# Will this change to a Trainium2 kernel pass its check?

The kernel runs 3 model parts in a row (gemma, jetmoe, whisper) on the 8 cores of one Trainium2 chip. It is written with Tile and Bass and kept as a source tree under src/, which a build step joins into one file. The check builds it, runs it in the instruction-level simulator with the race detector on, and compares the outputs with a reference. The source before the change passes.

## The change

~~~diff
--- /dev/null
+++ b/src/common/pipeline.py
@@ -0,0 +1,42 @@
+from src.common.kernel import ALU
+from src.common.order import mm
+def held(tiles):
+    return [getattr(t, "tile", t) for t in tiles]
+class Semaphores:
+    def __init__(self, tc, name, sets):
+        self.sets = [[tc.alloc_semaphore(f"{name}{n}{part}") for part in ("a", "b", "act", "out")] for n in range(sets)]
+        self.turns = 0
+    def next(self):
+        n, use = self.turns % len(self.sets), self.turns // len(self.sets) + 1
+        self.turns += 1
+        return (*self.sets[n], use)
+def group(k, out, pairs, sem):
+    pairs = list(pairs)
+    for n, (lhsT, rhs) in enumerate(pairs):
+        last = k.nc.tensor.matmul(out, lhsT, rhs, start=n == 0, stop=n == len(pairs) - 1)
+    last.then_inc(sem, 1)
+    return len(pairs)
+def gated(k, sems, gate, up, func, act, out, tiles):
+    nc = k.nc
+    a, b, acted, done, use = sems.next()
+    with k.tc.tile_critical(name="gated", done={(done, 1): held(tiles)}):
+        n = group(k, *gate, a) + group(k, *up, b)
+        nc.scalar.wait_ge(a, use)
+        nc.scalar.activation(act, gate[0], func).then_inc(acted, 1)
+        nc.vector.wait_ge(acted, use)
+        nc.vector.wait_ge(b, use)
+        nc.vector.tensor_tensor(out, act, up[0], ALU.mult).then_inc(done, 1)
+    yield mm(n, gate[0].shape[-1])
+def copied(k, sems, ps, pairs, out, tiles):
+    nc = k.nc
+    a, _, _, done, use = sems.next()
+    with k.tc.tile_critical(name="copied", done={(done, 1): held(tiles)}):
+        n = group(k, ps, pairs, a)
+        if sems.turns % 2:
+            nc.scalar.wait_ge(a, use)
+            nc.scalar.copy(out, ps).then_inc(done, 1)
+        else:
+            nc.vector.wait_ge(a, use)
+            nc.vector.tensor_copy(out, ps).then_inc(done, 1)
+    yield mm(n, ps.shape[-1])
+
--- a/src/common/stream.py
+++ b/src/common/stream.py
@@ -1,41 +1,58 @@
 from src.common.arena import width
 SEMAPHORES = 12
 PACKET = 13000
+class Place:
+    def __init__(self, name, shape, dtype, sources):
+        self.name, self.shape, self.dtype, self.sources = name, shape, dtype, sources
+        self.tile, self.span, self.released = None, None, False
+    def __getitem__(self, index):
+        assert self.tile is not None, f"{self.name} is used before the ring has room for it"
+        return self.tile[index]
 class Stream:
     def __init__(self, tc, arena, span):
         self.tc, self.nc, self.arena = tc, tc.nc, arena
         self.base, self.size = arena.spans[span]
         self.cursor, self.turn = 0, 0
+        self.waiting, self.live = [], []
         self.sems = [tc.alloc_semaphore(f"stream{n}") for n in range(SEMAPHORES)]
     def room(self, name, shape, dtype):
-        t = self._next(name, shape, dtype)
-        self.nc.vector.memset(t[0:1, 0, 0:1], 0.0)
-        return t
-    def _take(self, shape, dtype):
-        need = width(dtype)
-        for n in shape[1:]:
-            need *= n
-        need = (need + 63) // 64 * 64
-        if self.cursor + need > self.size:
-            self.cursor = 0
-        self.cursor += need
-        return self.base + self.cursor - need
-    def _next(self, name, shape, dtype):
-        return self.arena.raw(name, shape, dtype, self._take(shape, dtype))
+        return self.load(name, shape, dtype)
     def load(self, name, shape, dtype, *sources):
-        t = self._next(name, shape, dtype)
+        place = Place(name, shape, dtype, sources)
+        self.waiting.append(place)
+        return place
+    def release(self, *places):
+        for p in places:
+            p.released = True
+        self.live = [p for p in self.live if not p.released]
+        self.go_on()
+    def go_on(self):
+        while self.waiting:
+            place = self.waiting[0]
+            need = width(place.dtype)
+            for n in place.shape[1:]:
+                need *= n
+            need = (need + 63) // 64 * 64
+            at = self.cursor if self.cursor + need <= self.size else 0
+            if any(at < p.span[1] and p.span[0] < at + need for p in self.live):
+                return
+            self.cursor = at + need
+            place.span = (at, at + need)
+            place.tile = self.arena.raw(place.name, place.shape, place.dtype, self.base + at)
+            self.live.append(self.waiting.pop(0))
+            if place.sources:
+                self._start(place)
+    def _start(self, place):
+        t, done, n = place.tile, {}, 0
         sem = self.sems[self.turn % len(self.sems)]
         self.turn += 1
-        done = {}
         with self.tc.tile_critical(name="stream", done=done):
-            n = 0
-            for s in sources:
-                out, in_ = (s[0](t), s[1]) if isinstance(s, tuple) else (t[: shape[0]], s)
-                for a, b in self._pieces(in_, dtype):
+            for s in place.sources:
+                out, in_ = (s[0](t), s[1]) if isinstance(s, tuple) else (t[: place.shape[0]], s)
+                for a, b in self._pieces(in_, place.dtype):
                     self.nc.sync.dma_start(out=out[:, a:b], in_=in_[:, a:b]).then_inc(sem, 16)
                     n += 1
             done[(sem, 16 * n)] = [t]
-        return t
     @staticmethod
     def _pieces(source, dtype):
         rows = source.shape[1]
--- a/src/gemma/ffn.py
+++ b/src/gemma/ffn.py
@@ -1,15 +1,18 @@
 from src.common.arena import BF16, F32
-from src.common.kernel import ACT, ALU
-from src.common.order import mm
+from src.common.kernel import ACT
+from src.common.pipeline import copied, gated
 from src.common.rows import moving
 from src.gemma.config import D, FT, KT, TOK
 CHUNK = 384
-def to_rows(k, innerT, weight, i, send, columns):
+def to_rows(k, sems, innerT, weight, i, send, columns, last=False):
     for n in range(columns.start, columns.stop, CHUNK):
         ps = k.acc([128, CHUNK])
         blocks = [weight(f, n) for f in range(innerT.shape[1])]
-        yield from k.steps(ps[:], ((innerT[:, f, i * 128 : (i + 1) * 128], w) for f, w in enumerate(blocks)), CHUNK, 9)
-        k.evac(send[:, n - columns.start : n - columns.start + CHUNK], ps[:])
+        pairs = [(innerT[:, f, i * 128 : (i + 1) * 128], w) for f, (w, _) in enumerate(blocks)]
+        tiles = [innerT, ps, send, blocks[0][1]]
+        yield from copied(k, sems, ps[:], pairs, send[:, n - columns.start : n - columns.start + CHUNK], tiles)
+        if last:
+            k.stream.release(blocks[0][1])
 def load_hidden(k):
     blocks = []
     for b in range(3):
@@ -22,19 +25,14 @@
 def load_down(k):
     src = k.ins["gemma_w_down"].rearrange("(f p) d -> p f d", p=128)
     blocks = [k.stream.load("g_down", [128, FT, CHUNK], BF16, src[:, :, n : n + CHUNK]) for n in range(0, D, CHUNK)]
-    return lambda f, n: blocks[n // CHUNK][:, f, :]
-def hidden(k, hT, blocks, fs, tiles, hid):
-    nc, n = k.nc, 128 * len(tiles)
+    return lambda f, n: (blocks[n // CHUNK][:, f, :], blocks[n // CHUNK])
+def hidden(k, sems, hT, blocks, fs, tiles, hid):
+    n = 128 * len(tiles)
     at = slice(tiles.start * 128, tiles.stop * 128)
     for f in fs:
         b, j = divmod(f, 3)
-        cut = slice(j * 128, j * 128 + 128)
-        banks = []
-        for w in blocks[b]:
-            ps = k.acc([128, TOK])
-            yield from k.steps(ps[:, 0:n], ((w[:, kt, cut], moving(hT, kt, tiles)) for kt in range(KT)), n)
-            banks.append(ps)
+        g, u = k.acc([128, TOK]), k.acc([128, TOK])
+        product = [(ps[:, 0:n], [(w[:, kt, j * 128 : j * 128 + 128], moving(hT, kt, tiles)) for kt in range(KT)]) for ps, w in zip((g, u), blocks[b])]
         t = k.place("g_gelu", [128, TOK], F32, at=2048 * (f % 2))
-        nc.scalar.activation(t[:, 0:n], banks[0][:, 0:n], ACT.Gelu_apprx_tanh)
-        nc.vector.tensor_tensor(hid[:, f, at], t[:, 0:n], banks[1][:, 0:n], ALU.mult)
+        yield from gated(k, sems, *product, ACT.Gelu_apprx_tanh, t[:, 0:n], hid[:, f, at], [hT, *blocks[b], g, u, t, hid])
 
--- a/src/gemma/layer.py
+++ b/src/gemma/layer.py
@@ -1,5 +1,6 @@
 from src.common.arena import BF16
 from src.common.order import Event
+from src.common.pipeline import Semaphores
 from src.gemma import attention, ffn, front, qkv, stages
 from src.gemma.config import BLOCKS, D, FT, KT, TT
 SCATTERED, GATHERED = 8000, 6000
@@ -14,6 +15,7 @@
         self.send = [k.place("send", [128, D], BF16, at=4608 * (i % 2)) for i in range(8)]
         self.recv = [k.place("recv", [128, D], BF16, at=4608 * (i % 4)) for i in range(8)]
         self.hT = k.place("g_hT", [128, TT, 8, 288], BF16)
+        self.copies = Semaphores(k.tc, "copy", 3)
         self.ready = [Event() for _ in range(TT)]
         self.done = [Event() for _ in range(TT)]
     def load(self):
@@ -44,12 +46,13 @@
         def rows_out(i):
             attention.mix(k, p[i], self.v, f.rs, i, self.mixT)
             yield 1000
-            yield from ffn.to_rows(k, self.mixT, lambda f, n: self.wo[:, f, n : n + ffn.CHUNK], i, self.send[i], range(D))
+            yield from ffn.to_rows(k, self.copies, self.mixT, lambda f, n: (self.wo[:, f, n : n + ffn.CHUNK], self.wo), i, self.send[i], range(D))
             landed = round1.scatter(self.recv[i][:], self.send[i][:])
             k.line.spawn(self.middle(i, landed, round1), rank=1, delay=SCATTERED)
         for i in (0, 1):
             f.squares(i)
             yield from f.transpose(i, self.cols)
+            k.stream.release(f.x[i])
         f.scales(0)
         for i in (0, 1):
             yield from qkv.values(k, self.wv, f.xT[0], i, self.v)
@@ -58,21 +61,25 @@
         for i in (2, 3):
             f.squares(i)
             yield from f.transpose(i, self.cols)
+            k.stream.release(f.x[i])
         p.update(attention.weights(k, self.qT, self.kT, self.mask, (0, 1)))
         yield 600
         for i in (2, 3):
             yield from qkv.values(k, self.wv, f.xT[1], i, self.v)
+        k.stream.release(self.wv)
         f.scales(1)
         yield from rows_out(0)
         yield from rows_out(1)
         yield from qkv.fill(k, self.tabs, f.rs, 1)
         yield from group(1)
+        k.stream.release(self.wk, self.wq, *f.xT)
         yield from meanwhile(range(0, 4))
         p.update(attention.weights(k, self.qT, self.kT, self.mask, (2, 3)))
         yield 1200
         yield from meanwhile(range(4, 10))
         yield from rows_out(2)
         yield from rows_out(3)
+        k.stream.release(self.wo)
     def middle(self, i, landed, round1):
         k = self.k
         landed()
@@ -83,17 +90,18 @@
         arrivals[0]()
         k.line.fire(self.ready[i], 0)
     def inner(self):
-        args = (self.k, self.hT, self.blocks)
+        args = (self.k, self.k.gates, self.hT, self.blocks)
         yield self.ready[1]
         yield from ffn.hidden(*args, range(0, 3), range(0, 2), self.hid)
         yield self.ready[3]
-        yield from ffn.hidden(*args, range(0, 3), range(2, 4), self.hid)
-        yield from ffn.hidden(*args, range(3, FT), range(0, 4), self.hid)
+        for b in range(FT // 3):
+            yield from ffn.hidden(*args, range(3 * b, 3 * b + 3), range(0 if b else 2, 4), self.hid)
+            self.k.stream.release(*self.blocks[b])
     def outer(self, round2, after, last):
         k = self.k
         for i in range(TT):
             send, recv = self.send[4 + i], self.recv[4 + i]
-            yield from ffn.to_rows(k, self.hid, self.down, i, send, range(D))
+            yield from ffn.to_rows(k, self.copies, self.hid, self.down, i, send, range(D), i == TT - 1)
             landed = round2.scatter(recv[:], send[:])
             if i == TT - 1:
                 last()
--- a/src/jetmoe/experts.py
+++ b/src/jetmoe/experts.py
@@ -1,6 +1,7 @@
 from src.common.arena import BF16, F32
-from src.common.kernel import ACT, ALU
+from src.common.kernel import ACT
 from src.common.order import mm
+from src.common.pipeline import gated
 from src.jetmoe.config import BLOCK, CAP, D, FT, INNER, KT, SLOT_TILES
 def load(k):
     gate_up, down = [], []
@@ -15,16 +16,14 @@
         down.append(k.stream.load("m_down", [128, FT, w], BF16, src))
     return [gate_up[n : n + 2] for n in range(0, len(gate_up), 2)], down
 def hidden(k, hgT, blocks, hid, fs):
-    nc = k.nc
     for f in fs:
         b, at = divmod(f, 3)
         ps = k.acc([128, 2, CAP])
-        for n, w in enumerate(blocks[b]):
-            k.matmuls(ps[:, n, :], ((w[:, kt, at * 128 : at * 128 + 128], hgT[:, kt, :]) for kt in range(KT)))
+        product = [(ps[:, n, :], [(w[:, kt, at * 128 : at * 128 + 128], hgT[:, kt, :]) for kt in range(KT)]) for n, w in enumerate(blocks[b])]
         t = k.place("m_act", [128, CAP], F32, at=640 * (f % 2))
-        nc.scalar.activation(t[:], ps[:, 0, :], ACT.Silu)
-        nc.vector.tensor_tensor(hid[:, f, :], t[:], ps[:, 1, :], ALU.mult)
-        yield mm(2 * KT, CAP)
+        yield from gated(k, k.gates, *product, ACT.Silu, t[:], hid[:, f, :], [hgT, *blocks[b], ps, t, hid])
+        if at == 2 or f == FT - 1:
+            k.stream.release(*blocks[b])
 def shrink(k, hid, down, yT, y):
     nc = k.nc
     for n in range(KT):
@@ -33,6 +32,8 @@
         k.matmuls(ps[:], ((down[b][:, f, at * 128 : at * 128 + 128], hid[:, f, :]) for f in range(FT)))
         k.evac(yT[:, n, :], ps[:])
         yield mm(FT, CAP)
+        if at == 2 or n == KT - 1:
+            k.stream.release(down[b])
         if n % 4 == 1 and n > 4:
             yield from rows(k, yT, y, n - 5)
     yield 0, 400
--- a/src/jetmoe/layer.py
+++ b/src/jetmoe/layer.py
@@ -55,6 +55,7 @@
             if hs is not None:
                 yield from shared.back(k, hs, i - 1, self.hsT)
             hs = yield from shared.product(k, turned[i], i, self.w, self.slots)
+        k.stream.release(self.w)
         k.line.fire(self.shared, 0)
         yield 0, 1000
         yield from shared.back(k, hs, TT - 1, self.hsT)
--- a/src/schedule.py
+++ b/src/schedule.py
@@ -3,6 +3,7 @@
 from src.common.arena import BF16
 from src.common.kernel import ACT, Kernel
 from src.common.order import Event, Timeline
+from src.common.pipeline import Semaphores
 from src.gemma.config import WIDTH
 from src.gemma.layer import Gemma
 from src.jetmoe.gates import Slots
@@ -15,27 +16,29 @@
     with ExitStack() as stack:
         k = Kernel(tc, stack, sbuf_map(), ins, outs)
         k.line = Timeline()
+        k.gates = Semaphores(tc, "gate", 2)
         gemma, whisper = Gemma(k), Whisper(k)
         gemma.load_vectors()
         gemma.load()
         whisper.memory.load()
+        gemma.load_ffn()
+        moe = JetMoe(k, gemma)
+        moe.load()
+        whisper.load()
+        k.stream.go_on()
         gemma.rows.load()
         slots = Slots(k)
         whisper.load_vectors()
-        gemma.load_ffn()
+        landing = [Landing(k, f"y{n}") for n in range(2)]
         zero = k.place("c_zero", [128, WIDTH], BF16)
         k.nc.vector.memset(zero[:], 0.0)
-        landing = [Landing(k, f"y{n}") for n in range(2)]
-        for one in landing:
-            one.clear(zero)
-        moe = JetMoe(k, gemma)
-        moe.load()
-        whisper.load()
         rounds = k.exchange
         def main():
             gemma.prepare()
             yield from gemma.attend(rounds.open([*gemma.recv[0:4], gemma.hT], 8), whisper.memory.turn)
             yield from whisper.remember(gemma.cols[:, 54:57])
+            for one in landing:
+                one.clear(zero)
             k.line.spawn(slots.make(k), rank=4)
             moe.slots = slots
             whisper.prepare()
@@ -47,15 +50,15 @@
             yield from moe.main(lambda: rounds.open([*moe.recv, whisper.h_all[0]], 5))
             k.preload(ACT.Sqrt)
             yield moe.finished[0]
-            yield from whisper.main(rounds.current, moe.y1[0:64, 0, :], last_round, opened, crossing)
+            yield from whisper.main(rounds.current, moe.y1[0:64, 0, :], last_round, opened, collect)
         opened = Event()
         def last_round():
             yield moe.finished[3]
             rounds.open([*whisper.buffers, *(one.rows for one in landing)], SENDS + 2)
             k.line.fire(opened, 0)
-        def crossing():
-            for n, rows in enumerate((gemma.rows.y0, moe.y1)):
-                k.line.spawn(landing[n].collect(rounds.current, rows, outs[n]), rank=4, delay=6000 * n)
+            collect(0)
+        def collect(n):
+            k.line.spawn(landing[n].collect(rounds.current, (gemma.rows.y0, moe.y1)[n], outs[n]), rank=4)
         k.line.spawn(main(), rank=5)
         with tc.manual_schedule(engines={E.PE, E.Pool, E.Activation, E.DVE}):
             k.line.run()
--- a/src/whisper/layer.py
+++ b/src/whisper/layer.py
@@ -46,7 +46,7 @@
         ps = steps.summed(k, self.recv[n], columns)
         k.nc.vector.tensor_tensor(new, ps, new, ALU.add)
         yield 1500
-    def main(self, exchange, y1, last_round, opened, crossing):
+    def main(self, exchange, y1, last_round, opened, collect):
         k, c = self.k, self.cols
         nc = k.nc
         mask = selfattn.mask(k)
@@ -63,11 +63,11 @@
         part = steps.product(k, selfattn.pairs(k, k.mixT, self.wo), 640)
         yield from self.scattered(exchange, 0, part, 640, xs[0], self.bias["b_o"], xs[1])
         yield from self.gathered(exchange, 1, xs[1], st[1], c["g_c"], c["b_c"], ACT.Exp)
-        crossing()
         yield from cross.attend(k, k.hT, self.wcq, c, self.memory.kT, self.memory.v, exchange, self.every)
         part = steps.product(k, selfattn.pairs(k, k.mixT, self.wco), D)
         yield from self.scattered(exchange, 1, part, D, xs[1], self.bias["b_co"], xs[2])
         yield from self.gathered(exchange, 2, xs[2], st[2], c["g_m"], c["b_m"], ACT.Gelu_apprx_tanh)
+        collect(1)
         hid = ffn.hidden(k, k.hT, self.up, c["b_up"])
         part = steps.product(k, ffn.pairs(hid, self.down), D)
         yield from self.scattered(exchange, 2, part, D, xs[2], self.bias["b_down"], xs[3])
--- a/src/whisper/memory.py
+++ b/src/whisper/memory.py
@@ -22,6 +22,8 @@
                 k.nc.tensor.transpose(ps[:, j, :], self.mem[:, j, kt * 128 : kt * 128 + 128], k.consts.ident[:])
             k.evac(self.memT[:, kt, :], ps[:].rearrange("p j t -> p (j t)"))
             yield mm(RT, 128)
+        if tiles.stop == KT:
+            k.stream.release(self.mem)
     def keys(self, bias):
         k = self.k
         for m, (at, n) in enumerate(TILES):
@@ -30,6 +32,7 @@
                 k.matmuls(ps[0:n, :], ((self.w[0][:, kt, at : at + n], self.memT[:, kt, c : c + 384]) for kt in range(KT)))
                 k.nc.vector.tensor_scalar(self.kT[0:n, m, c : c + 384], ps[0:n, :], bias[0:n, m : m + 1], None, ALU.add)
                 yield mm(KT, 384)
+        k.stream.release(self.w[0])
     def values(self):
         k = self.k
         for f in range(RT):
@@ -37,4 +40,5 @@
             k.matmuls(ps[:], ((self.memT[:, kt, f * 128 : f * 128 + 128], self.w[1][:, kt, :]) for kt in range(KT)))
             k.nc.vector.tensor_tensor(self.v[:, f, :], ps[:], self.bias[:], ALU.add)
             yield mm(KT, MINE)
+        k.stream.release(self.w[1], self.memT)
 
~~~

## Review

The diff replaces Stream's immediate placement by Place objects that get a tile only when go_on finds room, and frees them by release. This look starts from the names stream and raw in the diff: which lines of src/ load into or take room from the stream, and which lines define arena.raw and the spans?

~~~text
$ grep -rnE 'stream|\.raw\(|def raw|spans|\.room\(|SEMAPHORES|alloc_semaphore|tile_critical' src
src/jetmoe/experts.py:11:            gate_up.append(k.stream.load(f"m_{name}", [128, KT, w], BF16, src))
src/jetmoe/experts.py:15:        down.append(k.stream.load("m_down", [128, FT, w], BF16, src))
src/jetmoe/shared.py:8:    return k.stream.load("s_gu", [128, KT, 2, SHARED], BF16, *w)
src/jetmoe/shared.py:10:    return k.stream.load("s_sd", [128, D], BF16, k.ins["jetmoe_w_sd"][0:128, :])
src/whisper/selfattn.py:7:    w = {n: k.stream.load(f"w_{n}", [128, KT, MINE], BF16, k.ins[f"whisper_w_{n}"].rearrange("(k p) f -> p k f", p=128)) for n in "qkv"}
src/whisper/selfattn.py:9:    o = k.stream.load(
src/whisper/cross.py:7:    q = k.stream.load("w_cq", [128, KT, MINE], BF16, k.ins["whisper_w_cq"].rearrange("(k p) f -> p k f", p=128))
src/whisper/cross.py:9:    o = k.stream.load(
src/whisper/memory.py:12:        k, s = self.k, self.k.stream
src/whisper/memory.py:15:        self.memT = s.room("memT", [128, KT, FRAMES], BF16)
src/whisper/ffn.py:5:    up = k.stream.load("w_up", [128, KT, HIDDEN], BF16, k.ins["whisper_w_up"].rearrange("(k p) f -> p k f", p=128))
src/whisper/ffn.py:6:    down = k.stream.load("w_down", [128, FT, D], BF16, k.ins["whisper_w_down"].rearrange("(f p) d -> p f d", p=128))
src/gemma/layer.py:20:        k, s = self.k, self.k.stream
src/gemma/layer.py:28:        self.front.room()
src/gemma/front.py:13:        self.x.append(self.k.stream.load("x", [128, D], BF16, self.k.ins["gemma_x"][i * 128 : (i + 1) * 128, :]))
src/gemma/front.py:15:        self.xT = [self.k.stream.room("xT", [128, KT, 256], BF16) for _ in range(2)]
src/gemma/ffn.py:19:            pair.append(k.stream.load(f"g_{name}", [128, KT, 384], BF16, src))
src/gemma/ffn.py:24:    blocks = [k.stream.load("g_down", [128, FT, CHUNK], BF16, src[:, :, n : n + CHUNK]) for n in range(0, D, CHUNK)]
src/common/arena.py:12:    def __init__(self, tc, stack, spans):
src/common/arena.py:13:        self.tc, self.spans = tc, spans
src/common/arena.py:19:        offset, size = self.spans[name]
src/common/arena.py:25:        return self.raw(name, shape, dtype, offset + at)
src/common/arena.py:26:    def raw(self, name, shape, dtype, offset):
src/common/stream.py:2:SEMAPHORES = 12
src/common/stream.py:7:        self.base, self.size = arena.spans[span]
src/common/stream.py:9:        self.sems = [tc.alloc_semaphore(f"stream{n}") for n in range(SEMAPHORES)]
src/common/stream.py:24:        return self.arena.raw(name, shape, dtype, self._take(shape, dtype))
src/common/stream.py:30:        with self.tc.tile_critical(name="stream", done=done):
src/common/kernel.py:7:from src.common.stream import Stream
src/common/kernel.py:14:    def __init__(self, tc, stack, spans, ins, outs):
src/common/kernel.py:16:        self.arena = Arena(tc, stack, spans)
src/common/kernel.py:17:        self.stream = Stream(tc, self.arena, "ring")
src/plan.py:23:def stack(spans, base, items):
src/plan.py:25:        spans[name] = (base, size)
~~~

The grep listed some of the loads called through k.stream, with arena.raw defined at src/common/arena.py:26 and the ring opened at src/common/kernel.py:17. The new Place.tile comes from arena.raw, so this look follows that line: what does arena.raw do with tiles that overlap in bytes, and does it tell the Tile scheduler about the earlier owner?

~~~text
$ cat -n src/common/arena.py | sed -n '1,50p'
1	import concourse.bass as bass
2	from concourse import mybir
3	F32 = mybir.dt.float32
4	BF16 = mybir.dt.bfloat16
5	I32 = mybir.dt.int32
6	KB = 1024
7	SBUF_BYTES = 206 * KB
8	BANK = 2 * KB
9	def width(dtype):
10	    return 2 if dtype == BF16 else 4
11	class Arena:
12	    def __init__(self, tc, stack, spans):
13	        self.tc, self.spans = tc, spans
14	        self.pool = stack.enter_context(tc.tile_pool(name="arena", bufs=1))
15	        self.banks = stack.enter_context(tc.tile_pool(name="banks", bufs=1, space=bass.MemoryType.PSUM))
16	        self.turn = {}
17	        self.count = 0
18	    def place(self, name, shape, dtype, at=0):
19	        offset, size = self.spans[name]
20	        need = width(dtype)
21	        for n in shape[1:]:
22	            need *= n
23	        assert at + need <= size, f"{name}: {at} + {need} > {size}"
24	        assert offset + size <= SBUF_BYTES, f"{name} ends at {offset + size}"
25	        return self.raw(name, shape, dtype, offset + at)
26	    def raw(self, name, shape, dtype, offset):
27	        self.count += 1
28	        full = [128, *shape[1:]]
29	        t = self.pool.tile(full, dtype, name=f"{name}_{self.count}", offset=offset)
30	        return t
31	    def bank(self, ring, shape, dtype=F32):
32	        i = self.turn.get(ring, 0)
33	        self.turn[ring] = i + 1
34	        self.count += 1
35	        return self.banks.tile([128, *shape[1:]], dtype, name=f"ps{self.count}", offset=ring[i % len(ring)] * BANK)
~~~

src/common/arena.py lines 26-30 place a tile in a pool at a fixed offset, so overlapping tiles are left to the pool; lines 31-35 give a PSUM bank in turn from a ring. The callers of gated take its banks from k.acc in the diff. This look follows src/common/kernel.py:14: which banks does acc use?

~~~text
$ cat -n src/common/kernel.py | sed -n '1,70p'
1	import concourse.bass as bass
2	from concourse import mybir
3	from src.common.arena import Arena, F32
4	from src.common.consts import Consts
5	from src.common.exchange import Exchange
6	from src.common.order import mm
7	from src.common.stream import Stream
8	ACT = mybir.ActivationFunctionType
9	ALU = mybir.AluOpType
10	class Kernel:
11	    X = mybir.AxisListType.X
12	    ds = staticmethod(bass.ds)
13	    float32 = F32
14	    def __init__(self, tc, stack, spans, ins, outs):
15	        self.tc, self.nc, self.ins, self.outs = tc, tc.nc, ins, outs
16	        self.arena = Arena(tc, stack, spans)
17	        self.stream = Stream(tc, self.arena, "ring")
18	        self.exchange = Exchange(tc)
19	        self.consts = Consts(tc.nc, self.arena)
20	        self.pool_id = tc.nc.gpsimd.partition_id()
21	        self.flip = 0
22	    def place(self, name, shape, dtype, at=0):
23	        return self.arena.place(name, shape, dtype, at)
24	    def acc(self, shape, dtype=F32, ring=(0, 1, 2, 3)):
25	        return self.arena.bank(ring, shape, dtype)
26	    def fold(self, shape):
27	        return self.arena.bank((4,) if self.line.idle else (4, 5), shape, F32)
28	    def tr(self, shape, dtype=mybir.dt.bfloat16, ring=(6, 7)):
29	        return self.arena.bank(ring, shape, dtype)
30	    def evac(self, out, in_):
31	        self.flip += 1
32	        if self.flip % 2:
33	            self.nc.scalar.copy(out, in_)
34	        else:
35	            self.nc.vector.tensor_copy(out, in_)
36	    def matmuls(self, out, pairs):
37	        pairs = list(pairs)
38	        for n, (lhsT, rhs) in enumerate(pairs):
39	            self.nc.tensor.matmul(out, lhsT, rhs, start=n == 0, stop=n == len(pairs) - 1)
40	    def preload(self, func):
41	        t = self.place("c_table", [128, 1], F32)
42	        self.nc.scalar.activation(t[0:1, :], self.consts.row[0:1, 3:4], func)
43	    def keep_warm(self, bank):
44	        columns = 240
45	        out = self.arena.bank((bank,), [128, columns], F32)
46	        def idle(ns):
47	            for _ in range(int(0.7 * ns / mm(1, columns))):
48	                self.nc.tensor.matmul(out[:], self.consts.ident[:], self.consts.fold[:], start=True, stop=True)
49	        self.line.idle = idle
50	    def steps(self, out, pairs, columns, every=6):
51	        pairs = list(pairs)
52	        for n, (lhsT, rhs) in enumerate(pairs):
53	            self.nc.tensor.matmul(out, lhsT, rhs, start=n == 0, stop=n == len(pairs) - 1)
54	            if n % every == every - 1 and n < len(pairs) - 1:
55	                yield mm(every, columns)
56	        yield mm((len(pairs) - 1) % every + 1, columns)
~~~

src/common/kernel.py:24-25 shows acc rotating over four banks, and the tile ps [128, 2, CAP] in the experts' hidden holds both products in one such bank, so ACT may now read half 0 while PE writes half 1. gated's own wait before the activation is on a alone. This look follows CAP and TOK from the diff: what sizes do CAP, TOK, D, KT, FT have?

~~~text
$ grep -rnE '^(CAP|TOK|D|KT|FT|TT|INNER|BLOCK|BLOCKS|SLOT_TILES|WIDTH|MINE|RT|FRAMES|HIDDEN|SHARED|SENDS)\b.*=|^[A-Z, ]+ = |"ring"|'"'"'ring'"'"'|ring =' src
src/jetmoe/config.py:2:D = 2048
src/jetmoe/config.py:3:KT = D // 128
src/jetmoe/config.py:4:TT = 4
src/jetmoe/config.py:5:INNER = 2816
src/jetmoe/config.py:6:FT = INNER // 128
src/jetmoe/config.py:7:SHARED = 176
src/jetmoe/config.py:8:TOKENS = 512
src/jetmoe/config.py:9:CAP = 160
src/jetmoe/config.py:10:REST = CAP - 128
src/jetmoe/config.py:11:BOTH = REST + SHARED - 128
src/jetmoe/config.py:12:BLOCK = 384
src/jetmoe/config.py:13:SLOT_TILES = ((0, 128), (128, REST))
src/jetmoe/config.py:14:EPS = 1e-5
src/jetmoe/config.py:15:CUTS = [(PARTS, 0, 128), (PARTS - 16, 128, WIDTH)]
src/jetmoe/config.py:17:SPEC = {
src/jetmoe/layer.py:7:SCATTERED, GATHERED = 8000, 6000
src/jetmoe/layer.py:8:BRANCH = 12
src/jetmoe/overflow.py:4:PASS = 128
src/jetmoe/overflow.py:5:PASSES = -(-(TOKENS - CAP) // PASS)
src/whisper/selfattn.py:5:HIDE = -1e6
src/whisper/config.py:1:D = 1280
src/whisper/config.py:2:KT = D // 128
src/whisper/config.py:3:TOK = 96
src/whisper/config.py:4:HEADS = 5
src/whisper/config.py:5:MINE = HEADS * 64
src/whisper/config.py:6:FRAMES = 768
src/whisper/config.py:7:RT = FRAMES // 128
src/whisper/config.py:8:HIDDEN = 640
src/whisper/config.py:9:FT = HIDDEN // 128
src/whisper/config.py:10:EPS = 1e-5
src/whisper/config.py:11:SCALE = 0.125
src/whisper/config.py:12:TILES = ((0, 128), (128, 128), (256, 64))
src/whisper/config.py:13:CHUNK = 320
src/whisper/config.py:14:BLOCKS, WIDTH = 4, 384
src/whisper/config.py:15:PARTS = BLOCKS * 16
src/whisper/config.py:16:CUTS = ((PARTS, 0, 128), (PARTS - 16, 128, WIDTH))
src/whisper/config.py:17:GROUP = ("core_a", "core_b")
src/whisper/config.py:19:SPEC = {
src/whisper/layer.py:6:SCATTERED, GATHERED, SENDS = 5000, 5000, 7
src/whisper/vectors.py:4:COLUMNS = [(f"b_{n}", MINE) for n in ("q", "k", "v", "cq")] + [("b_up", HIDDEN)]
(86 lines in all)
~~~

The diff's gated lets ACT read ps[:, 0, :] on semaphore a while PE accumulates ps[:, 1, :], in one bank from acc. Do the docs state a rule for two engines in one PSUM bank, and where is tile_critical defined with done?

~~~text
$ grep -rnE 'def tile_critical|same (PSUM )?bank|bank (collision|conflict|race)|psum.*(collision|conflict|race|fatal)|(collision|conflict|fatal).*(psum|PSUM|bank)' docs
(library or docs, not printed)
~~~

CAP is 160 at src/jetmoe/config.py:9, so the tile ps of the experts' hidden takes 2 * 160 * 4 = 1280 bytes, inside one 2048-byte bank. The docs grep pointed to the psum page, lines 183-189, on bank collisions, and to the Tile page, line 303. This look reads the former: does an ACT read beside a PE write in one bank fail, and how?

~~~text
$ cat -n docs/trainium-docs/memories/02-psum.md | sed -n '181,216p'
(library or docs, not printed)
~~~

The diff hands its tiles to tile_critical with done. Where in the library are tile_critical, its done argument and a PSUM bank check of the simulator or the race detector named?

~~~text
$ grep -rnE 'def tile_critical|def manual_schedule|PSUM_COLLISION|psum_collision|bank_race|same.bank|race_detector.*bank|bank.*race|critical.*done' lib/concourse
(library or docs, not printed)
~~~

The psum page says that unordered accesses of two engines to one bank and quadrant raise a bank conflict in the race detector whatever their bytes. The library grep pointed to tile_critical at lib/concourse/tile_rust.pyi:849. The diff's gated runs inside one: does Tile still order banks between the instructions inside a critical, and how is the done count taken when a semaphore is reused?

~~~text
$ cat -n lib/concourse/tile_rust.pyi | sed -n '845,924p'
(library or docs, not printed)
~~~

The stub lines show tile_critical's signature, with done as a map from semaphore and count to a list of AP; they did not say whether banks are ordered inside, nor how counts are taken. gated and Stream._start in the diff pass done. Which lines of the Tile page state the rules of tile_critical, its data dependencies and its done counts?

~~~text
$ grep -rnE 'tile_critical|done=' docs/trainium-docs/programming-models/02-tile.md
(library or docs, not printed)
~~~

The Tile page says, at line 118, that a section's body is raw Bass, whose instructions get no waits from Tile against one another, and at line 147 that done values count from the section's entry. It pointed on to lines 149-160 for the limits. The diff's gated and copied reuse done semaphores, which copied raises from ACT and DVE by turns: what does the page require for shared semaphores?

~~~text
$ cat -n docs/trainium-docs/programming-models/02-tile.md | sed -n '135,166p'
(library or docs, not printed)
~~~

The page shows that with done= an instruction of the body is held until prior uses of the tensors it accesses are over, and that the entry count is added to the body's waits on listed semaphores, yet Tile adds no waits between the body's own instructions; the bank hazard in moe hidden stays unguarded. Still open is the ring of src/common/stream.py with release(self.w) in src/jetmoe/layer.py: what is loaded there, and when are hidden and the weights used?

~~~text
$ cat -n src/jetmoe/layer.py | sed -n '14,75p'
14	        self.recv = [k.place("m_recv", [128, D], BF16, at=4096 * i) for i in range(TT)]
15	        self.hsT = [k.place(f"m_hsT{m}", [128, 512], BF16) for m in range(2)]
16	        self.y1 = k.place("g_own", [PARTS, TT, WIDTH], BF16)
17	        self.ready = [Event() for _ in range(TT)]
18	        self.finished = [Event() for _ in range(TT)]
19	        self.shared, self.returned, self.quiet = Event(), Event(), False
20	    @property
21	    def gain(self):
22	        return self.gemma.cols[:, 36:54]
23	    def load(self):
24	        k = self.k
25	        self.w = shared.load(k)
26	        self.blocks, self.down = experts.load(k)
27	        self.sd = shared.load_down(k)
28	    def hush(self):
29	        self.quiet = True
30	    def take_over(self, round2):
31	        k, g = self.k, self.gemma
32	        def stage(i, landed, recv):
33	            landed()
34	            yield from g.rows.last(i, recv)
35	            x = g.rows.y0[0:PARTS, i, :]
36	            h = k.place("g_h", [128, WIDTH], BF16, at=768 * (i % 2))
37	            yield from rows.rms(k, h[0:PARTS, :], x, g.rows.st[4 + i], CUTS, D, EPS)
38	            arrived = round2.gather_rows(self.h_all[:, i, :], h[0:PARTS, :], BLOCKS)
39	            self.quiet = self.quiet and i < TT - 1
40	            yield 100, GATHERED
41	            arrived()
42	            k.line.fire(self.ready[i], 0)
43	        return stage
44	    def share(self):
45	        k, turned, hs = self.k, {}, None
46	        def turn(i):
47	            yield self.ready[i]
48	            while self.quiet:
49	                yield 0, 400
50	            turned[i] = yield from shared.turned(k, self.h_all, i, self.gain)
51	        yield from turn(0)
52	        for i in range(TT):
53	            if i + 1 < TT:
54	                yield from turn(i + 1)
55	            if hs is not None:
56	                yield from shared.back(k, hs, i - 1, self.hsT)
57	            hs = yield from shared.product(k, turned[i], i, self.w, self.slots)
58	        k.line.fire(self.shared, 0)
59	        yield 0, 1000
60	        yield from shared.back(k, hs, TT - 1, self.hsT)
61	        k.line.fire(self.returned, 0)
62	    def main(self, round3):
63	        k = self.k
64	        hgT = k.place("m_hgT", [128, KT, CAP], BF16)
65	        hid = k.place("m_hidT", [128, FT, CAP], BF16)
66	        yT = k.place("m_yT", [128, KT, CAP], BF16)
67	        y = [k.place("m_y", [128, D], BF16, at=4096 * m) for m in range(2)]
68	        yield self.shared
69	        yield from dispatch.taken(k, self.h_all, self.slots, self.gain, hgT)
70	        yield self.returned
71	        for send in self.send:
72	            k.nc.gpsimd.memset(send[:], 0.0)
73	        yield from experts.hidden(k, hgT, self.blocks, hid, range(0, BRANCH))
74	        overflow.add(k, self.slots, self.h_all, self.gain, self.send)
75	        shared.load_rest(k, y[1])
~~~

src/jetmoe/layer.py lines 25-27 load s_gu, then the expert blocks, then s_sd, and line 57 ends the uses of self.w shown there, ahead of the diff's release; s_sd has no release in the diff. The first grep showed stack at src/plan.py:23. How many bytes has the ring, and does that leave room for s_sd and the later whisper weights?

~~~text
$ cat -n src/plan.py | sed -n '1,60p'
1	from src.common.arena import KB, SBUF_BYTES
2	CONSTS = (
3	    ("c_ramp", 1024), ("c_row", 32), ("c_table", 32), ("c_zero", 768), ("c_ident", 256), ("c_ident32", 512), ("c_fold", 480), ("c_fold0", 480), ("c_fold1", 480),
4	    ("c_same", 512), ("vec_cols", 256), ("w_rows", 256), ("w_cols", 384), ("w_bv", 640), ("w_bias", 2304),
5	)
6	ROWS = (
7	    ("g_own", 3072), ("g_x1", 6144), ("g_y0", 3072), ("g_gain", 1536), ("g_row", 256), ("g_h", 1536), ("g_shard", 1152), ("row_junk", 768), ("row_sum", 1536),
8	    ("g_stat", 32),
9	)
10	SLOTS = (("m_small", 512), ("m_pick", 1280), ("m_scaled", 1280), ("m_back", 1024), ("m_hsT0", 1024), ("m_hsT1", 1024))
11	ATTENTION = (
12	    ("g_qT", 2048), ("g_kT", 2048), ("g_v", 2048), ("g_mixT", 2048), ("cosT", 2048), ("sinT", 2048), ("cos_in", 1024), ("sin_in", 1024),
13	    ("g_rot", 4096), ("g_th", 3072), ("g_p", 3072), ("g_pT", 1536), ("g_cs", 1024), ("g_soft", 128),
14	)
15	FFN = (("g_hid", 9216), ("g_gelu", 4096), ("gap", 8320), ("m_tri", 512), ("m_hs", 832), ("m_silu", 1408))
16	EXPERT = (("m_hgT", 5120), ("m_hidT", 7040), ("m_y", 8192), ("m_act", 1280), ("w_x", 4608))
17	OVERFLOW = (("o_act", 512), ("o_hid", 256), ("o_pos", 32))
18	WHISPER = (
19	    ("w_hT", 1920), ("w_qT", 576), ("w_kT", 576), ("w_v", 640), ("w_sc", 1920), ("w_p", 4608), ("w_pT", 2304), ("w_mix", 640),
20	    ("w_mixT", 576), ("w_part", 2560), ("w_hid", 960), ("w_small", 512), ("w_st", 64), ("w_tail", 192), ("w_mask", 384),
21	)
22	TRAFFIC = (("w_h", 2 * 3072), ("w_recv", 3 * 2560), ("w_every", 512))
23	def stack(spans, base, items):
24	    for name, size in items:
25	        spans[name] = (base, size)
26	        base += (size + 31) // 32 * 32
27	    return base
28	def sbuf_map():
29	    s = {}
30	    at = 0
31	    for items in (CONSTS, ROWS, SLOTS, (("w_ckT", 4608), ("w_cv", 3840), ("send", 9216), ("recv", 18432))):
32	        at = stack(s, at, items)
33	    regions = (
34	        ((("g_hT", 18432),), (("m_h_all", 18432),), (("m_recv", 16384),), TRAFFIC),
35	        (ATTENTION, FFN, EXPERT, WHISPER, (("c_tmp", 1024), ("c_tmp2", 32))),
36	    )
37	    for region in regions:
38	        at = max(stack(s, at, items) for items in region)
39	    s["c_mask"] = (s["m_hsT0"][0], 1536)
40	    s["vec_rows"] = (s["send"][0], 256)
41	    s["w_h0"] = (s["g_x1"][0], 3072)
42	    stack(s, s["w_x"][0], OVERFLOW)
43	    stack(s, stack(s, s["send"][0], (("m_send", 16384),)), (("o_w", 8192), ("o_pick", 3072)))
44	    stack(s, s["m_y"][0], (("o_down", 4096), ("o_hgT", 4096)))
45	    s["m_hT"], s["m_yT"] = (s["m_y"][0], 8192), (s["m_hgT"][0], 5120)
46	    s["g_junk"] = (s["send"][0] + 4608, 4608)
47	    s["ring"] = (at, (SBUF_BYTES - at) // 64 * 64)
48	    return s
~~~

src/plan.py:47 gives the ring what is left of 206 KB after line 38, so its exact size and the room for s_sd and the whisper weights were not worked out and stay open. One question for the check is whether ACT's read of one half of the experts' bank beside PE's writes to the other half is reported.

## Verdict

1. The change moves the products of gemma's ffn.hidden and to_rows and of the experts' hidden into tile_critical bodies (gated, copied). Ring tiles are placed when go_on finds room, at its call in src/schedule.py or at a release.
2. Before, the experts' matmuls, Silu and multiplication were plain Tile instructions. The Tile page, line 303, has Tile order any same-bank pair within one tensor, other than two matmuls or PE transposes.
3. Now the body is raw. The Tile page, lines 118 and 153, gives waits for earlier work at the body's accesses, but none between its own instructions.
4. In jetmoe hidden both products lie in one tile, [128, 2, CAP]. CAP is 160, so 2 * 160 * 4 = 1280 bytes, within the 2048-byte bank that arena.bank and acc give. The kernel's own wait before the activation is on a alone, which the gate group's last matmul raises. PE goes straight on to the up group, whose semaphore b only DVE awaits. ACT's read of half 0 and PE's writes to half 1 are unordered in one bank over all partitions. The psum page, line 206, says that the race detector raises a conflict whatever the bytes. This should fire.
5. In gemma hidden, g and u come from two acc calls and take two banks of the ring of four, so the same overlap is harmless there.
6. Shared done semaphores: lines 147 and 157 count from entry and hold increments back; in gated a, b and acted rise by one per use on one engine each, in copied a does. That point is closed.
7. Open, weighed lower: ring room, release order, s_sd without a release in the diff, and the moved landing clear and collect.

Forecast: data race.

## The check

~~~text
tile_stack_gemma_jetmoe_whisper.py: 36 modules, 1631 lines
E   concourse.bass_interp.WorkerRaceCondition: Worker process crashed during simulation: 1 (exit code 1), 2 (exit code 1), 3 (exit code 1), 4 (exit code 1), 5 (exit code 1), 6 (exit code 1), 7 (exit code 1), 8 (exit code 1)
E   Worker 1 raised bass_rust.PsumBankConflict: PSUM bank conflict (core 0): Activation READ(ps420_3157) and the earlier PE WRITE(ps420_3157) both use PSUM bank 0, partitions 0-31, and nothing orders them: the earlier instruction is PE instruction #2423 and engine Activation is only synchronized with PE instructions through #2420. Two engines may not access one 2048-byte PSUM bank within the same 32-partition quadrant at the same time, reads included and whether or not their bytes overlap (here partitions 0-127 on PE and 0-127 on Activation): the bank is one single-ported RAM per partition and the hardware does not arbitrate. On trn2 the NEFF runs to completion and NRT reports TRAINIUM_NC_ERROR_TYPE_PSUM_COLLISION (NRT_EXEC_COMPLETED_WITH_ERR, code 1004), a colliding read can return corrupted data and a colliding Activation or DVE write is mostly dropped; measured for every pairing of a PE write, an Activation read or write and a DVE read or write in one block, clean across quadrants and across banks. Order the two with a semaphore wait, or put them on different banks. (neuron-cc's s
E   Prior Instruction I-3179 :  PE Matmult out=[dt.float32@ps420_3157_set+160:[[320, 128], [1, 160]]] in=[dt.bfloat16@m_hgT_382_2814_set+320:[[2560, 128], [1, 160]], dt.bfloat16@m_up_322_2213_set+768:[[6144, 128], [1, 128]]] start_tensor_calc=False stop_tensor_calc=False tile_size=(128, 128) tile_position=(0, 0)  layer=timed_kernel
E   Current Instruction I-3194 : ACT Activation wait:S[DVE_88]>=219 out=[dt.float32@m_act_421_3158_set:[[160, 128], [1, 160]]] in=[dt.float32@ps420_3157_set:[[320, 128], [1, 160]], 0, 1, 0] func=ActivationFunctionType.Silu  update:S[gate0act]++1 layer=timed_kernel
E   Prior WRITE AP: PhysicalAccessPattern(ap=[[320, 128], [1, 160]], offset=160, dtype=dt.float32, dynamic_ap_info=None, memref='ps420_3157', memsetref='ps420_3157_set', shape_register=None, bass_ap=None)
E   Current READ AP: PhysicalAccessPattern(ap=[[320, 128], [1, 160]], offset=0, dtype=dt.float32, dynamic_ap_info=None, memref='ps420_3157', memsetref='ps420_3157_set', shape_register=None, bass_ap=None)
E   Prior Instruction Traceback:
E     File "test_sim_stack_gemma_jetmoe_whisper.py", line 1161, in test_tile_stack_gemma_jetmoe_whisper
E       _rtest()
E     File "test_sim_stack_gemma_jetmoe_whisper.py", line 867, in test_tile_stack_gemma_jetmoe_whisper
E       _ret = tile_stack_gemma_jetmoe_whisper_kernel(tc, ins, outs)
E     File "src/main.py:8, in tile_stack_gemma_jetmoe_whisper_kernel
E       schedule__run(tc, ins, outs)
E     File "src/schedule.py:64, in schedule__run
E       k.line.run()
E     File "src/common/order.py:30, in run
E       said = next(thread[2])
E     File "src/schedule.py:50, in main
E       yield from moe.main(lambda: rounds.open([*moe.recv, whisper.h_all[0]], 5))
E     File "src/jetmoe/layer.py:74, in main
E       yield from jetmoe_experts__hidden(k, hgT, self.blocks, hid, range(0, jetmoe_layer__BRANCH))
E     File "src/jetmoe/experts.py:24, in jetmoe_experts__hidden
E       yield from common_pipeline__gated(k, k.gates, *product, common_kernel__ACT.Silu, t[:], hid[:, f, :], [hgT, *blocks[b], ps, t, hid])
E     File "src/common/pipeline.py:23, in common_pipeline__gated
E       n = common_pipeline__group(k, *gate, a) + common_pipeline__group(k, *up, b)
E     File "src/common/pipeline.py:16, in common_pipeline__group
E       last = k.nc.tensor.matmul(out, lhsT, rhs, start=n == 0, stop=n == len(pairs) - 1)
E   Current Instruction Traceback:
E     File "test_sim_stack_gemma_jetmoe_whisper.py", line 1161, in test_tile_stack_gemma_jetmoe_whisper
E       _rtest()
E     File "test_sim_stack_gemma_jetmoe_whisper.py", line 867, in test_tile_stack_gemma_jetmoe_whisper
E       _ret = tile_stack_gemma_jetmoe_whisper_kernel(tc, ins, outs)
E     File "src/main.py:8, in tile_stack_gemma_jetmoe_whisper_kernel
E       schedule__run(tc, ins, outs)
E     File "src/schedule.py:64, in schedule__run
E       k.line.run()
E     File "src/common/order.py:30, in run
E       said = next(thread[2])
E     File "src/schedule.py:50, in main
E       yield from moe.main(lambda: rounds.open([*moe.recv, whisper.h_all[0]], 5))
...
E       yield from common_pipeline__gated(k, k.gates, *product, common_kernel__ACT.Silu, t[:], hid[:, f, :], [hgT, *blocks[b], ps, t, hid])
E     File "src/common/pipeline.py:25, in common_pipeline__gated
E       nc.scalar.activation(act, gate[0], func).then_inc(acted, 1)
E   (The other workers' errors are in this exception's `raised`, and on stderr.)
1 failed
~~~

## Finding the cause

The check reported a bank conflict in bank 0: ACT's Silu read of ps420 at offset 0 against a PE write at offset 160 of that tile, as src/common/pipeline.py:23-25 issues them, from src/jetmoe/experts.py:24. This look follows that last line: how does the changed hidden stand, and what else names its tile ps?

~~~text
$ cat -n src/jetmoe/experts.py | sed -n '17,50p'
17	    return [gate_up[n : n + 2] for n in range(0, len(gate_up), 2)], down
18	def hidden(k, hgT, blocks, hid, fs):
19	    for f in fs:
20	        b, at = divmod(f, 3)
21	        ps = k.acc([128, 2, CAP])
22	        product = [(ps[:, n, :], [(w[:, kt, at * 128 : at * 128 + 128], hgT[:, kt, :]) for kt in range(KT)]) for n, w in enumerate(blocks[b])]
23	        t = k.place("m_act", [128, CAP], F32, at=640 * (f % 2))
24	        yield from gated(k, k.gates, *product, ACT.Silu, t[:], hid[:, f, :], [hgT, *blocks[b], ps, t, hid])
25	        if at == 2 or f == FT - 1:
26	            k.stream.release(*blocks[b])
27	def shrink(k, hid, down, yT, y):
28	    nc = k.nc
29	    for n in range(KT):
30	        b, at = divmod(n, 3)
31	        ps = k.acc([128, CAP])
32	        k.matmuls(ps[:], ((down[b][:, f, at * 128 : at * 128 + 128], hid[:, f, :]) for f in range(FT)))
33	        k.evac(yT[:, n, :], ps[:])
34	        yield mm(FT, CAP)
35	        if at == 2 or n == KT - 1:
36	            k.stream.release(down[b])
37	        if n % 4 == 1 and n > 4:
38	            yield from rows(k, yT, y, n - 5)
39	    yield 0, 400
40	    yield from rows(k, yT, y, KT - 4)
41	def rows(k, yT, y, n):
42	    for (at, w), out in zip(SLOT_TILES, y):
43	        ps = k.tr([128, 4, 128])
44	        for j in range(4):
45	            k.nc.tensor.transpose(ps[0:w, j, :], yT[:, n + j, at : at + w], k.consts.ident[:])
46	        k.evac(out[0:w, n * 128 : n * 128 + 512], ps[0:w].rearrange("p j d -> p (j d)"))
47	        yield 250
~~~

A cure that gives each product a bank of its own draws twice from acc, whose default ring was read at src/common/kernel.py:24. Which lines of src/ call acc or gated, and does each caller of gated keep gate and up in separate tiles?

~~~text
$ grep -rnE '\.acc\(|gated\(|keep_warm\(|\.bank\(' src
src/jetmoe/dispatch.py:7:        ps = k.acc([128, 3, CAP])
src/jetmoe/experts.py:21:        ps = k.acc([128, 2, CAP])
src/jetmoe/experts.py:24:        yield from gated(k, k.gates, *product, ACT.Silu, t[:], hid[:, f, :], [hgT, *blocks[b], ps, t, hid])
src/jetmoe/experts.py:31:        ps = k.acc([128, CAP])
src/jetmoe/overflow.py:29:    sums = [k.acc([128, 4, PASS]) for _ in range(4)]
src/jetmoe/overflow.py:56:            ps = k.acc([128, 512])
src/jetmoe/shared.py:28:    ps = k.acc([128, 2, SHARED])
src/jetmoe/combine.py:7:        ps = k.acc([128, 512])
src/whisper/selfattn.py:26:        ps = k.acc([128, 3, TOK])
src/whisper/selfattn.py:32:    vp = k.acc([128, MINE])
src/whisper/selfattn.py:51:        mx = k.acc([128, 3, TOK])
src/whisper/cross.py:23:        halves = [k.arena.bank((0, 1, 2, 4), [128, 384], F32) for _ in range(2)]
src/whisper/cross.py:35:    op = k.arena.bank((3,), [128, MINE], F32)
src/whisper/steps.py:35:    ps = k.acc([128, 3, TOK])
src/whisper/steps.py:46:        ps = k.acc([128, CHUNK])
src/whisper/memory.py:31:                ps = k.acc([128, 384])
src/whisper/memory.py:39:            ps = k.acc([128, MINE])
src/whisper/ffn.py:11:        ps = k.acc([128, TOK])
src/schedule.py:49:            k.keep_warm(5)
src/gemma/attention.py:17:        ps = k.acc([128, 384])
src/gemma/attention.py:42:        mx = k.acc([128, 128])
src/gemma/ffn.py:9:        ps = k.acc([128, CHUNK])
src/gemma/ffn.py:34:        g, u = k.acc([128, TOK]), k.acc([128, TOK])
src/gemma/ffn.py:37:        yield from gated(k, sems, *product, ACT.Gelu_apprx_tanh, t[:, 0:n], hid[:, f, at], [hT, *blocks[b], g, u, t, hid])
src/gemma/qkv.py:15:    ps = k.acc([128, 2, 256])
src/gemma/qkv.py:28:    ps = k.acc([128, 2, 256])
src/gemma/qkv.py:38:    ps = k.acc([128, 256])
src/common/pipeline.py:19:def gated(k, sems, gate, up, func, act, out, tiles):
src/common/kernel.py:25:        return self.arena.bank(ring, shape, dtype)
src/common/kernel.py:27:        return self.arena.bank((4,) if self.line.idle else (4, 5), shape, F32)
src/common/kernel.py:29:        return self.arena.bank(ring, shape, dtype)
src/common/kernel.py:43:    def keep_warm(self, bank):
src/common/kernel.py:45:        out = self.arena.bank((bank,), [128, columns], F32)
~~~

The lines show that src/jetmoe/experts.py:21-24 puts both products in one tile ps, whereas src/gemma/ffn.py:34, the other caller of gated, draws g and u from acc apart. The open points on the ring, the release order and the moved landing collect were not read further. Does the check pass once the experts' two products lie in two banks?

The detector names ACT's Silu read of ps420 at offset 0 and PE's matmul write at offset 160 in PSUM bank 0. src/jetmoe/experts.py:21 draws one tile [128, 2, CAP], 2 * 160 * 4 = 1280 bytes, thus one bank of 2048. In src/common/pipeline.py:23 PE issues the gate group, which raises a, and then at once the up group. The kernel's own wait on ACT before line 25's activation is on a alone, so ACT reads half 0 while PE may write half 1. The body of a tile_critical gets no waits from Tile between its own instructions, so the bank order that Tile gave the old code is gone. The change to gated set it off. Separate acc tiles take neighbouring banks of the ring (0, 1, 2, 3) and keep the overlap of Silu with the up group.

~~~diff
--- a/src/jetmoe/experts.py
+++ b/src/jetmoe/experts.py
@@ -18,10 +18,10 @@
 def hidden(k, hgT, blocks, hid, fs):
     for f in fs:
         b, at = divmod(f, 3)
-        ps = k.acc([128, 2, CAP])
-        product = [(ps[:, n, :], [(w[:, kt, at * 128 : at * 128 + 128], hgT[:, kt, :]) for kt in range(KT)]) for n, w in enumerate(blocks[b])]
+        g, u = k.acc([128, CAP]), k.acc([128, CAP])
+        product = [(ps[:], [(w[:, kt, at * 128 : at * 128 + 128], hgT[:, kt, :]) for kt in range(KT)]) for ps, w in zip((g, u), blocks[b])]
         t = k.place("m_act", [128, CAP], F32, at=640 * (f % 2))
-        yield from gated(k, k.gates, *product, ACT.Silu, t[:], hid[:, f, :], [hgT, *blocks[b], ps, t, hid])
+        yield from gated(k, k.gates, *product, ACT.Silu, t[:], hid[:, f, :], [hgT, *blocks[b], g, u, t, hid])
         if at == 2 or f == FT - 1:
             k.stream.release(*blocks[b])
 def shrink(k, hid, down, yT, y):
~~~

The bank conflict in the experts' hidden should go away, since g and u lie in different banks and done lists both for their next owners. The check likely passes; a later failure in the ring's releases or the moved landing collect is not excluded, as those lines were not read.

~~~text
tile_stack_gemma_jetmoe_whisper.py: 36 modules, 1631 lines
Relative error of output 0 in the simulator: 6.394e-03
Relative error of output 1 in the simulator: 7.468e-03
Relative error of output 2 in the simulator: 9.029e-03
1 passed
~~~

The fix was run again with one part left out at a time (lines of the changed kernel):
- src/jetmoe/experts.py:21: needed; without it: E   NameError: name 'g' is not defined
- src/jetmoe/experts.py:24: needed; without it: E   NameError: name 'ps' is not defined

## Why

In the changed src/jetmoe/experts.py, hidden keeps both products in one PSUM tile, ps, of shape [128, 2, CAP]; with CAP 160 that is 1280 bytes, inside one bank. In src/common/pipeline.py, gated issues the gate and up groups back to back on PE, while its own wait before Silu is on semaphore a, raised by the gate group's last matmul. The run stopped with PsumBankConflict: Activation's read of ps420 at offset 0 and PE's write at offset 160, in bank 0, with nothing ordering them. With g and u drawn by two acc calls and gated unchanged, the check passed. In these runs, one bank for both products failed where gated's section left Silu and the up group unordered; it held in the source before the change, outside such a section, and separate banks held inside it.

Read before the verdict: src/common/arena.py:1-50, src/common/kernel.py:1-70, docs/trainium-docs/memories/02-psum.md:181-216, lib/concourse/tile_rust.pyi:845-924, docs/trainium-docs/programming-models/02-tile.md:135-166, src/jetmoe/layer.py:14-75, src/plan.py:1-60.
